# Will this change to a Trainium2 kernel pass its check?

The kernel runs 3 model parts in a row (falcon, hunyuan, whisper) on the 8 cores of one Trainium2 chip. It is written with Tile and Bass and kept as a source tree under src/, which a build step joins into one file. The check builds it, runs it in the instruction-level simulator with the race detector on, and compares the outputs with a reference. The source before the change passes.

## The change

~~~diff
--- a/src/falcon/down.py
+++ b/src/falcon/down.py
@@ -1,6 +1,6 @@
 from concourse import bass
 from src.common.base import ALU, BF, F32, P
-from src.common.evacuate import ACT
+from src.common.evacuate import ACT, DVE, copy
 from src.common.exchange import Move
 from src.common.handover import Rows
 from src.common.layout import KB
@@ -26,13 +26,15 @@
         pe = lambda: _matmuls(k, s, 0, acc, f0, 4)
         return f"{tag}.0.{f0}", mm_us(DC, 4), pe, [k.hid_ready[s][f0 // 4], k.ready_down[0][f0 // 4]]
     first, k.down_pe[s, 0] = k.plan.accumulate(bank, [step(f0) for f0 in range(0, KF, 4)], 50 + s, scope=tag)
-    op, done, last = k.ops(tag), k.own[s], k.down_pe[s, 0]
+    op, last = k.ops(tag), k.down_pe[s, 0]
     if s < NS - 1:
-        final = lambda: nc.vector.tensor_tensor(done[:], acc[:], rest[:], ALU.add)
+        final = lambda: nc.vector.tensor_tensor(k.own[s][:], acc[:], rest[:], ALU.add)
         return op(f"{tag}.final", {"dve": (0.1 + dve_us(DC), final)}, [last, *waits], 5, closes=[first])
     add = lambda: nc.vector.tensor_tensor(rest[:], acc[:], rest[:], ALU.add)
     added = op(f"{tag}.own", {"dve": (0.1 + dve_us(DC), add)}, [last, k.down_base[s]], 5, closes=[first])
-    final = lambda: nc.vector.tensor_copy(done[:], rest[:])
+    def final():
+        k.own.append(k.at("rest", [P, DC], BF, f"own{s}", plus=4 * KB))
+        nc.vector.tensor_copy(k.own[s][:], rest[:])
     return op(f"{tag}.final", {"dve": (dve_us(DC), final)}, [added, *waits], 60)
 def _plan_for_peer(k, s, i, bank, rest, waits):
     nc, tag = k.nc, f"down{s}"
@@ -62,7 +64,7 @@
     return _plan_own(k, s, "s1", rest, [got])
 def make_outbuf(k):
     k.outbuf = [Rows(k.at("outbuf", [P, 8, DC], BF, f"outbuf{s}", plus=8 * s * KB)) for s in range(NS)]
-    k.own = [k.at("own", [P, DC], BF, f"own{s}", plus=s * KB) for s in range(NS - 1)] + [k.outbuf[NS - 1][:, 0, :]]
+    k.own = [k.at("own", [P, DC], BF, f"own{s}", plus=s * KB) for s in range(NS - 1)]
 def plan_gather(k, s, ready):
     gather = lambda: k.outbuf[s].share(k.exchange, k.own[s][:], "all")
     k.here[s] = k.send(f"gather{s}", gather, [ready], 5, (10.0, 11.0, 14.0)[s])
@@ -70,6 +72,8 @@
     lanes = lambda rank, _: ALL_ENGINES if rank < 4 else FAR_ENGINES
     with k.nc.named_scope("gather3"):
         k.outbuf[NS - 1].to_rank0(k.exchange, k.own[NS - 1][:], lanes, group="sent")
+def put_last(k):
+    copy(k.nc, DVE, k.outbuf[NS - 1][:, 0, :], k.own[NS - 1][:])
 def store_ops(k, s):
     def store(g):
         row = (2 * s + g) * P
--- a/src/falcon/plan.py
+++ b/src/falcon/plan.py
@@ -61,7 +61,6 @@
             plan_store(k, s)
     plan_ahead(k, loaded)
     k.plan.run()
-    print('PLOG', [(round(a,2),round(b,2),e,n) for a,b,e,n in k.plan.log if b>225 and e in('pe','dve','act','pool','sp')])
 def store_last(k):
     with k.nc.named_scope("store3"):
         for _, rank in arms(k.tc, ENG.SP):
--- a/src/hunyuan/ahead.py
+++ b/src/hunyuan/ahead.py
@@ -50,7 +50,7 @@
             one = op(f"{tag}.{j}", {"pe": (0.3 if n else 0.65, pe)}, [one, silu, behind], 39, scope="h_mods")
         done.append(one)
         op(tag + ".sum", {"dve": (0.3, total)}, [one], 8, scope="h_mods")
-def plan_ahead(k, f, loaded, gather_last, store_last):
+def plan_ahead(k, f, loaded, put_last, gather_last, store_last):
     op, send = f.plan.op, f.plan.send
     f.plan.add_banks("tp", len(k.memory.banks["tp"]))
     alloc_stats(k)
@@ -89,9 +89,10 @@
     settled = f.settle("settle_parts", "all", f.copied[3, 3], 9.0, 8.5)
     loads = plan_loads(k, f, turned[NT // 2 - 1], settled)
     gained = plan_text_kv(k, op, loads["text"], settled)
-    opened = op("h_open", {"pool": (0.9, lambda: open_first(k, f.outbuf[3]))}, [f.finished, f.here[2], summed, settled], 4, scope="h_open")
+    opened = op("h_open", {"pool": (0.9, lambda: open_first(k, f.outbuf[3]))}, [f.added[3], f.here[2], summed, settled], 4, scope="h_open")
     shared = send("h_share", lambda: text_share(k), [opened, gained], 4, 8.0)
-    gathered = send("gather3", gather_last, [shared], 6, 8.0)
+    gathered = send("gather3", gather_last, [shared, f.finished], 6, 8.0)
+    op("h_put3", {"dve": (0.35, put_last)}, [opened, f.finished], 8, scope="gather3")
     def store():
         hold(k.nc.sync, k.Vall[:])
         store_last()
--- a/src/schedule.py
+++ b/src/schedule.py
@@ -1,7 +1,7 @@
 from src.common.exchange import Block
 from src.falcon import plan as falcon
 from src.falcon.context import Falcon
-from src.falcon.down import gather_last
+from src.falcon.down import gather_last, put_last
 from src.hunyuan import plan as hunyuan
 from src.hunyuan.ahead import plan_ahead, plan_mods, receive
 from src.hunyuan.context import Hunyuan
@@ -15,7 +15,7 @@
     falcon.up_to_gelu(f, lambda free: plan_mods(h, f, free))
     def ahead(*args):
         hunyuan.take_rows(h, f.outbuf, f.out)
-        return plan_ahead(h, *args, lambda: gather_last(f), lambda: falcon.store_last(f))
+        return plan_ahead(h, *args, lambda: put_last(f), lambda: gather_last(f), lambda: falcon.store_last(f))
     falcon.down_and_out(f, lambda: receive(h), lambda: hunyuan.plan_first(h), ahead)
     hunyuan.load_w_co(h)
     hunyuan.to_x1(h)
~~~

## Review

The change moves the last own block of falcon from outbuf[3] slot 0 into a new tile in a region called rest, and delays the copy into outbuf. What does src/falcon/down.py say about rest, own, outbuf and the final operation?

~~~text
$ cat -n src/falcon/down.py | sed -n '1,80p'
1	from concourse import bass
2	from src.common.base import ALU, BF, F32, P
3	from src.common.evacuate import ACT
4	from src.common.exchange import Move
5	from src.common.handover import Rows
6	from src.common.layout import KB
7	from src.common.planner import Later, act_us, dve_us, mm_us
8	from src.common.topology import ALL_ENGINES, FAR_ENGINES, NEAR_ENGINES, xor_index
9	from src.common.weights import Weight, rows_apart
10	from src.falcon.config import DC, KF, NS
11	def plan_load_w_down(k, i, deps, prio, pace=None):
12	    def cols_of_peer(t, n):
13	        cols = bass.ds(xor_index(k.core.on(k.nc.sync) % 4, i) * DC, DC)
14	        return rows_apart(k.ins["w_down"][t * P : (t + n) * P, cols])
15	    key = ("w_up1", "w_down1", "w_down2", "w_up0")[i]
16	    k.w_down[i] = w = Weight(k, key, cols_of_peer, KF, DC, 4, whole=True, name=f"w_down{i}")
17	    plain = lambda part: lambda: k.stream.plain(w.load(part))
18	    k.ready_down[i] = [k.load(f"w_down{i}.{part}", 0.5, plain(part), deps, prio=prio, pace=pace) for part in range(4)]
19	def _matmuls(k, s, i, acc, f0=0, count=KF):
20	    hid = lambda f: k.hid[s][:, f, :]
21	    return k.w_down[i].moving(k.nc, acc.opened()[:], hid, ts=range(f0, f0 + count))
22	def _plan_own(k, s, bank, rest, waits):
23	    nc, tag = k.nc, f"down{s}"
24	    acc = Later(lambda: k.acc(bank, (P, DC), name="down"))
25	    def step(f0):
26	        pe = lambda: _matmuls(k, s, 0, acc, f0, 4)
27	        return f"{tag}.0.{f0}", mm_us(DC, 4), pe, [k.hid_ready[s][f0 // 4], k.ready_down[0][f0 // 4]]
28	    first, k.down_pe[s, 0] = k.plan.accumulate(bank, [step(f0) for f0 in range(0, KF, 4)], 50 + s, scope=tag)
29	    op, done, last = k.ops(tag), k.own[s], k.down_pe[s, 0]
30	    if s < NS - 1:
31	        final = lambda: nc.vector.tensor_tensor(done[:], acc[:], rest[:], ALU.add)
32	        return op(f"{tag}.final", {"dve": (0.1 + dve_us(DC), final)}, [last, *waits], 5, closes=[first])
33	    add = lambda: nc.vector.tensor_tensor(rest[:], acc[:], rest[:], ALU.add)
34	    added = op(f"{tag}.own", {"dve": (0.1 + dve_us(DC), add)}, [last, k.down_base[s]], 5, closes=[first])
35	    final = lambda: nc.vector.tensor_copy(done[:], rest[:])
36	    return op(f"{tag}.final", {"dve": (dve_us(DC), final)}, [added, *waits], 60)
37	def _plan_for_peer(k, s, i, bank, rest, waits):
38	    nc, tag = k.nc, f"down{s}"
39	    op, name = k.ops(tag), f"{tag}.{i}"
40	    acc = Later(lambda: k.acc(bank, (P, DC), name="down"))
41	    part = k.at("part", [P, DC], BF, f"part{s}_{i}", plus=(3 * s + i - 1) * DC * 2)
42	    def section():
43	        in_ = acc.open()[:]
44	        reads = [k.hid[s][:], k.w_down[i].chunks[0][0][:]]
45	        k.drain.run(f"down{s}_{i}", reads, [(lambda: _matmuls(k, s, i, acc), acc[:], ACT, part[:], part[:], in_)])
46	    k.down_pe[s, i] = a = op(name, {"pe": (mm_us(DC, KF), section)}, [*k.hid_ready[s], *k.ready_down[i]], 50 + s, opens=bank)
47	    b = op(name + ".copy", {"act": (act_us(DC), lambda: None)}, [a], 9, closes=[a])
48	    def plan(rank):
49	        return [Move.of(ALL_ENGINES if i == 1 else NEAR_ENGINES, part[:], [(rank ^ i, k.recv[s][:, i - 1, :])])]
50	    lag = 3.0 if s < NS - 1 else 21.0
51	    k.copied[s, i] = b
52	    c = k.send(name + ".send", lambda: k.exchange.deliver(plan, "all", [k.recv[s][:, i - 1, :]]), [b], 8, lag)
53	    add = lambda: nc.vector.tensor_tensor(rest[:], rest[:], k.recv[s][:, i - 1, :], ALU.add)
54	    return op(name + ".add", {"dve": (dve_us(DC), add)}, [c, *waits], 50 + s)
55	def plan_down(k, s):
56	    nc, tag = k.nc, f"down{s}"
57	    rest = k.at("rest", [P, DC], F32, f"rest{s}", plus=s * 2 * KB)
58	    add = lambda: nc.vector.tensor_tensor(rest[:], k.x2[s][:], k.b_down[:], ALU.add)
59	    k.down_base[s] = got = k.ops(tag)(f"{tag}.base", {"dve": (0.6, add)}, [k.hid_ready[s][0]], 50 + s)
60	    for i, bank in ((1, "acc"), (2, "s0"), (3, "acc")):
61	        k.added[s] = got = _plan_for_peer(k, s, i, bank, rest, [got])
62	    return _plan_own(k, s, "s1", rest, [got])
63	def make_outbuf(k):
64	    k.outbuf = [Rows(k.at("outbuf", [P, 8, DC], BF, f"outbuf{s}", plus=8 * s * KB)) for s in range(NS)]
65	    k.own = [k.at("own", [P, DC], BF, f"own{s}", plus=s * KB) for s in range(NS - 1)] + [k.outbuf[NS - 1][:, 0, :]]
66	def plan_gather(k, s, ready):
67	    gather = lambda: k.outbuf[s].share(k.exchange, k.own[s][:], "all")
68	    k.here[s] = k.send(f"gather{s}", gather, [ready], 5, (10.0, 11.0, 14.0)[s])
69	def gather_last(k):
70	    lanes = lambda rank, _: ALL_ENGINES if rank < 4 else FAR_ENGINES
71	    with k.nc.named_scope("gather3"):
72	        k.outbuf[NS - 1].to_rank0(k.exchange, k.own[NS - 1][:], lanes, group="sent")
73	def store_ops(k, s):
74	    def store(g):
75	        row = (2 * s + g) * P
76	        return lambda: k.outbuf[s].store(k.nc.sync, k.out[row : row + P, :], 4 * g, 4)
77	    return [store(g) for g in range(2)]
78	def plan_store(k, s):
79	    ops = enumerate(store_ops(k, s))
80	    lag = 2.5 if s < NS - 2 else 5.5
~~~

The lines of down.py showed gather_last sending k.own[NS-1] to rank 0 with group sent, and the store operations reading outbuf. How does src/falcon/plan.py order down_and_out, finished, added, here, and the last store?

~~~text
$ cat -n src/falcon/plan.py | sed -n '1,80p'
1	from src.common.base import BF, ENG, P
2	from src.common.exchange import Block
3	from src.common.layout import KB
4	from src.common.norms import RowStats
5	from src.common.topology import arms
6	from src.falcon.attention import plan_attention, plan_exchange_mix
7	from src.falcon.config import DC, KD, NB, NS
8	from src.falcon.constants import plan_constants, plan_zero_scores
9	from src.falcon.down import make_outbuf, plan_down, plan_gather, plan_load_w_down, plan_store, store_ops
10	from src.falcon.ln1 import plan_ln1_qkv
11	from src.falcon.oproj import plan_ln2, plan_loads_o, plan_o_proj
12	from src.falcon.up import plan_load_w_up, plan_up
13	def up_to_gelu(k, plan_more):
14	    k.w_up, k.ready_up, k.w_down, k.ready_down = {}, {}, {}, {}
15	    k.hid, k.hid_ready, k.up_read = {}, {}, {}
16	    k.h_mid = k.at("h", [P, 8, KD // 4 * P], BF, "h_mid", plus=8 * KB)
17	    k.h_in = k.at("h_in", [P, 8, KD // 2 * P], BF)
18	    k.mix_in = [k.at("mix_in", [P, 8, 2, P], BF, f"mix_in{s}", plus=s * 4 * KB) for s in range(NS)]
19	    k.h2 = [k.at("h2", [P, 4, 4, P], BF, f"h2_{s}", plus=s * 4 * KB) for s in range(NS)]
20	    k.st2 = [k.keep(f"st2_{s}", [P, 4, 6]) for s in range(NS)]
21	    k.stats2 = [RowStats(k.st2[s][:], k.keep(f"ln2_sums{s}", [P, 3])) for s in range(NS)]
22	    k.exchange.open(Block([k.h_mid, k.h_in, *k.mix_in, *k.h2, *k.st2], 21))
23	    plan_constants(k)
24	    plan_zero_scores(k)
25	    plan_ln1_qkv(k)
26	    plan_loads_o(k)
27	    k.junk = [(k.at("junk", [P, 512], BF, f"junk{n}", plus=n * KB), None) for n in range(2)]
28	    mix_src = [k.at("mix_src", [P, 2, 2, P], BF, f"mix_src{s}", plus=s * KB) for s in range(NS)]
29	    mixed = [plan_attention(k, j, mix_src[j // 2]) for j in range(NB)]
30	    sent = [plan_exchange_mix(k, s, mix_src[s], mixed[2 * s : 2 * s + 2]) for s in range(NS)]
31	    stats = [plan_o_proj(k, s, sent[s]) for s in range(NS)]
32	    k.h2_in = [plan_ln2(k, s, stats[s]) for s in range(NS)]
33	    qkv = lambda b: [k.k_done[b], k.q_done[b], k.v_done[b], k.v_done[b + 1]]
34	    plan_load_w_up(k, 0, k.x_read, 1.3, pace=k.k_done[4])
35	    plan_load_w_up(k, 2, [*k.x2_ready, k.x_done[1]], 1.4, pace=k.k_done[4])
36	    plan_load_w_up(k, 3, qkv(0) + qkv(2), 1.5, pace=k.k_done[4])
37	    plan_load_w_up(k, 1, qkv(4) + qkv(6), 1.6)
38	    for s in range(NS):
39	        after = [k.last_exp]
40	        if s:
41	            after.append(k.settle(f"settle_h2_{s - 1}", f"h2_{s - 1}", k.h2_in[s - 1], 8.0, 8.5))
42	        plan_up(k, s, [k.h2_in[s], k.o_done[2]], after)
43	    plan_load_w_down(k, 2, mixed, 1.7, pace=k.hid_ready[1][1])
44	    plan_load_w_down(k, 1, qkv(6), 1.8, pace=k.hid_ready[2][1])
45	    plan_load_w_down(k, 3, k.up_read[3][0:1], 1.9)
46	    plan_load_w_down(k, 0, k.up_read[3][1:2], 2.0)
47	    plan_more(mixed)
48	    k.plan.run()
49	def down_and_out(k, receive, plan_first, plan_ahead):
50	    k.exchange.close()
51	    make_outbuf(k)
52	    k.recv = [k.at("recv", [P, 3, DC], BF, f"recv{s}", plus=s * 3 * KB) for s in range(NS)]
53	    tiles = receive()
54	    k.exchange.open(Block([*k.recv, *k.outbuf[: NS - 1], *tiles], 3 * NS + NS + len(tiles)))
55	    loaded = k.load("guest", *plan_first(), [k.up_read[3][3]], prio=70)
56	    k.here, k.stored, k.down_base, k.down_pe, k.copied, k.added = {}, {}, {}, {}, {}, {}
57	    for s in range(NS):
58	        k.finished = plan_down(k, s)
59	        if s < NS - 1:
60	            plan_gather(k, s, k.finished)
61	            plan_store(k, s)
62	    plan_ahead(k, loaded)
63	    k.plan.run()
64	    print('PLOG', [(round(a,2),round(b,2),e,n) for a,b,e,n in k.plan.log if b>225 and e in('pe','dve','act','pool','sp')])
65	def store_last(k):
66	    with k.nc.named_scope("store3"):
67	        for _, rank in arms(k.tc, ENG.SP):
68	            if rank == 0:
69	                for store in store_ops(k, NS - 1):
70	                    store()
~~~

src/falcon/plan.py showed finished as the down3 result and outbuf opened only for slots before NS-1; outbuf[3] opens in open_first. The diff changes the dependencies of h_open, gather3 and a new h_put3 in src/hunyuan/ahead.py. Which operations surround them in that file, and what does open_first open?

~~~text
$ cat -n src/hunyuan/ahead.py | sed -n '79,135p'
79	    turned = {}
80	    for t0 in range(0, NT, 2):
81	        steps, deps, tag = turn_steps(k, t0, t0 + 1), [mod, *applied[t0:t0 + 2]], f"turn{t0}"
82	        turned[t0 // 2] = []
83	        for n in range(0, len(steps), 2):
84	            (pe, us, emit), (engine, us_out, out) = steps[n:n + 2]
85	            first = op(f"{tag}.{n}", {pe: (us, emit)}, deps, 52.5 + 0.1 * t0, opens="tp", scope="h_" + tag)
86	            done = op(f"{tag}.{n}.out", {engine: (us_out, out)}, [first], 4, closes=[first], scope="h_" + tag)
87	            turned[t0 // 2].append(done)
88	    heads_out = plan_qkv(k, f, op, turned, bias)
89	    settled = f.settle("settle_parts", "all", f.copied[3, 3], 9.0, 8.5)
90	    loads = plan_loads(k, f, turned[NT // 2 - 1], settled)
91	    gained = plan_text_kv(k, op, loads["text"], settled)
92	    opened = op("h_open", {"pool": (0.9, lambda: open_first(k, f.outbuf[3]))}, [f.finished, f.here[2], summed, settled], 4, scope="h_open")
93	    shared = send("h_share", lambda: text_share(k), [opened, gained], 4, 8.0)
94	    gathered = send("gather3", gather_last, [shared], 6, 8.0)
95	    def store():
96	        hold(k.nc.sync, k.Vall[:])
97	        store_last()
98	    op("h_store3", {"sp": (3.5, store)}, [gathered, loads["w_cq"]], 70)
99	    plan_late(k, op, loads["text"], summed)
100	    plan_attention(k, op, send, f.plan.add_banks, heads_out, k.last_mm, opened)
101	def open_first(k, outbuf):
102	    k.Kall = k.keep("Kall", [128, 8, 2, M_TXT], BF, "early")
103	    k.Vall = k.keep("Vall", [128, 8, 2, 2, E + 1], BF, "early")
104	    k.mixg = [k.keep(f"mixg{hf}", [HALF, 8, SL], BF, "early") for hf in range(2)]
105	    k.exchange.open(Block([k.Kall, k.Vall, *k.mixg, outbuf], 6))
106	def plan_late(k, op, loaded, mods):
107	    (pe, us, emit), (dve, us_out, out) = late_vector_steps(k, "tp")
108	    a = op("h_late", {pe: (us, emit)}, [loaded], 63, opens="tp", scope="h_late")
109	    b = op("h_late.out", {dve: (us_out, out)}, [a], 8, closes=[a], scope="h_late")
110	    finish = lambda: mod_bias(k, k.modT, k.vecT[:, 0:4 * KT])
111	    op("h_late.mods", {"dve": (0.15, finish)}, [b, mods], 8, scope="h_late")
112	def plan_text_kv(k, op, loaded, settled):
113	    at = lambda name, engine, us, emit, deps, prio, **kw: op(
114	        f"h_text.{name}", {engine: (us, emit)}, deps, prio, scope="h_text", **kw)
115	    memory = at("alloc", "dve", 0.1, lambda: alloc_text(k), [settled], 4)
116	    turned, normed = [], []
117	    for g in range(2):
118	        tp = Later(lambda: k.bank("tp", [128, 4, 256], BF, name="ttp"))
119	        a = at(f"turn{g}", "pe", 0.55, lambda g=g, tp=tp: text_turn(k, g, tp.open()), [loaded, memory], 59, opens="tp")
120	        turned.append(at(f"turned{g}", "dve", 0.65, lambda g=g, tp=tp: text_turned(k, g, tp), [a], 5, closes=[a]))
121	    for i in range(2):
122	        kv, cell = Later(lambda: k.bank("tp", [128, 2, SL], F32, name="kv")), {}
123	        def scale(i=i, cell=cell):
124	            cell["ss"] = rms_scale(k, k.kz[i][:])
125	        a = at(f"kv{i}", "pe", 1.45, lambda i=i, kv=kv: text_kv(k, i, kv.open()), turned, 59, opens="tp")
126	        b = at(f"bias{i}", "dve", 0.6, lambda i=i, kv=kv: text_bias(k, i, kv), [a], 5, closes=[a])
127	        c = at(f"rms{i}", "act", 0.9, scale, [b], 5)
128	        normed.append(at(f"norm{i}", "dve", 0.3, lambda i=i, cell=cell: rms_apply(k, k.kz[i][:], cell["ss"], k.kn[i][:]), [c], 5))
129	    tq = Later(lambda: k.bank("tp", [128, 2, 2, 128], BF, name="tkn"))
130	    a = at("gain", "pe", 0.3, lambda: text_gain(k, tq.open()), normed, 59, opens="tp")
131	    return at("gained", "act", 0.75, lambda: text_gained(k, tq), [a], 5, closes=[a])
132	def plan_loads(k, f, turned, settled):
133	    def w_o():
134	        k.wo = square(k, "w_o", lambda src: rows_along(src, KT))
135	        k.stream.section("w_o", [k.wo.loads()])
~~~

The lines of down.py showed rest{s} placed at plus s*2 KB as F32, so rest2 starts at 4 KB, the offset where the new own3 lies. Where does src/common/layout.py place rest, and which regions lie beside or over it?

~~~text
$ cat -n src/common/layout.py | sed -n '1,80p'
1	KB = 1024
2	END = 207 * KB + 512
3	SHARED = (209920, END)
4	FALCON = dict(
5	    w_up0=0, w_up1=16 * KB,
6	    x_late=0,
7	    h_in=16 * KB,
8	    w_o=32 * KB,
9	    mix_in=48 * KB,
10	    outbuf=32 * KB,
11	    own=76 * KB,
12	    h2=64 * KB,
13	    x2=80 * KB,
14	    mix_src=88 * KB,
15	    x=92 * KB, xn=100 * KB, h=108 * KB, w_qkv=124 * KB, v=148 * KB, ka=153 * KB, qa=161 * KB, pt=169 * KB,
16	    mix=181 * KB, junk=182 * KB,
17	    w_up2=92 * KB, w_up3=108 * KB, w_down1=124 * KB, w_down2=140 * KB, recv=156 * KB, part=168 * KB,
18	    rest=181 * KB,
19	)
20	FALCON_KEPT = [(189 * KB, SHARED[0])]
21	FALCON_BANKS = dict(acc=(0, 1), s0=(2,), s1=(3,), st=(4,), pv=(6, 7))
22	R4 = 0
23	R0 = R4 + 24640
24	R5 = R0 + 32768
25	E1 = R5 + 13824
26	R2 = E1 + 21440
27	R1 = R2 + 34144
28	R3 = R1 + 30976
29	E2 = R3 + 16896
30	E3 = E2 + 23904
31	HUNYUAN = dict(
32	    wmodA=156 * KB, wmodB=167 * KB, cond=180 * KB, silt=180 * KB + 352, sil=180 * KB + 384, part66=180 * KB + 416,
33	    mods=R2, bm01r=R2 + 11264, wqkv=R2 + 16896, bqkvr=R2 + 28512, hrows=R2 + 29920,
34	    bqkv=R2 - 1056, sq=R2 - 1568, ss=R2 - 1184, hT=R2, zn=R2 + 30048, z=R3 + 5632,
35	    w_o=R1, w_cq=R0, w_co=R2, qT=R4, kT=R4 + 3072, V=R4 + 6144, pt=R4 + 8288, mix=R4 + 22112,
36	    memx=R3, wckv=R5 + 8192,
37	    p=R4, cpt=R4 + 4096, mix2=R4 + 7168, mix2T=R4 + 9984, q2=R4 + 12096, x2b=R4 + 13632, csq=R4 + 15744,
38	    qc=R5, cT=R5 + 3072, x2rows=R5 + 5184, rall=R5 + 8000, x2tok=R5 + 11072, cAll=R3,
39	    w_up=R1, part=R1 + 16896, w_down=R0, hid=R0 + 22528,
40	    t4=R4, o=R4 + 5632, xb=R4 + 7168, u3=R4 + 17856, recv0=R1 + 25344, outg0=R1 + 28160, recv=R2, outg=R2 + 16896,
41	)
42	EARLY = [(E1, R2 - 1568), (E2, E3)]
43	HUNYUAN_KEPT = [(E3, SHARED[0])]
44	HUNYUAN_BANKS = dict(
45	    condT=(5,), modps=(6, 7), b01ps=(5,), bqkvps=(6,), turnh=(4,),
46	    tp=(4, 5, 6, 7),
47	    e=(0, 2),
48	    xot=(1, 2), mxt=(3,), acc=(0, 1, 2),
49	    cacc=(0, 1), cs=(3, 4, 7, 3, 0, 1, 4, 7), css=(2,), ctp=(5,), cpv=(6,), m2t=(2,), coacc=(0, 1, 7),
50	    mean=(3,), var=(4,), gps=(6,), bps=(5,), xps=(6, 7),
51	    up=(0, 1, 2, 3, 4, 5), dn=(6, 7, 6, 0, 1, 2) + (0, 1) * 6,
52	)
53	WHISPER = dict(
54	    mem0=R1 + 16896, mem1=R1 + 19456, mem2=R1 + 22016,
55	    memT=R1, w_up=R0, w_down=R2, w_coO=R0 + 22528, w_coC=R0 + 25088,
56	)
57	WHISPER_EARLY = [(E1, R2), (E2, E3), (R4 + 9280, R4 + 17856)]
58	WHISPER_BESIDE = [(R3, E2), (R1 + 7680, R1 + 16896), (R5, R5 + 11072), (R4 + 17856, R0), (R0 + 31744, R5),
59	                  (R0 + 16896, R0 + 22528), (R2 + 16896, R2 + 19712)]
60	WHISPER_BEHIND = [(R1 + 16896, R1 + 25344), (R0 + 26368, R0 + 31744), (R0 + 12800, R0 + 16896), (R4, R4 + 9280),
61	                  (R2 + 12800, R2 + 16896), (R2 + 19712, R1)]
62	WHISPER_KEPT = WHISPER_BESIDE + WHISPER_BEHIND
63	WHISPER_BANKS = dict(
64	    lnA=(5,), hT=(7, 5), b_qkv=(2,), xres=(3,), qk=(6,), v=(7,),
65	    qkT=(5,), qkcT=(7,), s=(6, 5, 7), sPT=(6,), smix=(5,),
66	    ahead=(2, 0, 1), memT=(0, 1), kv=(2, 3, 4), kv_late=(6, 7),
67	    x=(5, 6), gram=(7,),
68	    cqrows=(0,), cqgb=(5,), cq=(7,), cqT=(7,), cqcT=(5,),
69	    cs=(0, 3), PT=(0, 3, 1, 4), norm=(0,), co=(2,), coc=(5,),
70	    upgb=(4,), x2t=(7,), up=(0, 1, 2, 3, 4), dn=(7, 5, 0), ln3=(6,), red=(4,),
71	)
72	def _apart(what, spans):
73	    spans = sorted(spans)
74	    for (_, end), (start, _) in zip(spans, spans[1:]):
75	        assert end <= start, (what, end, start)
76	def _of(places, **sizes):
77	    return [(places[key], places[key] + size) for key, size in sizes.items()]
78	def check():
79	    for kept in (FALCON_KEPT, HUNYUAN_KEPT + EARLY, WHISPER_KEPT + WHISPER_EARLY):
80	        _apart("spans of a layer", kept + [SHARED])
~~~

Hazards named: own3 at 181+4 KB shares bytes with rest2 and lies inside the EARLY span E2 to E3 of src/common/layout.py; outbuf[3] slot 0 is now written after opening; gather3 may meet other counts. How does src/common/exchange.py count and order opens and sends?

~~~text
$ cat -n src/common/exchange.py | sed -n '1,80p'
1	from concourse import bass
2	from contextlib import ExitStack
3	from typing import NamedTuple, Sequence
4	from src.common.base import CHIP, NC
5	from src.common.topology import address_of, arms, mask_of, reaching
6	class Block(NamedTuple):
7	    tiles: list
8	    slots: int
9	class Move(NamedTuple):
10	    lanes: Sequence
11	    pieces: list
12	    @staticmethod
13	    def of(lanes, src, to):
14	        return Move(lanes, [(src, to)])
15	def arrivals(plan, rank):
16	    moves = [move for sender in range(NC) for move in plan(sender)]
17	    return sum(len(m.lanes) for m in moves if any(to == rank for _, dsts in m.pieces for to, _ in dsts))
18	class Group:
19	    def __init__(self, slot):
20	        self.slot, self.due, self.sources = slot, dict.fromkeys(range(NC), 0), {r: [] for r in range(NC)}
21	    def sent(self, rank, count, aps):
22	        self.due[rank] += count
23	        self.sources[rank] += aps
24	class Exchange:
25	    def __init__(self, tc, stack):
26	        self.tc, self.nc = tc, tc.nc
27	        self.cc = self.block = None
28	        stack.push(self._leave)
29	    def _leave(self, failed, *_):
30	        if failed is None:
31	            self.close()
32	    def open(self, block):
33	        self.close()
34	        self.block = ExitStack()
35	        opened = self.tc.collective(replica_groups=CHIP, sems=block.slots, shared_outs=[t[:] for t in block.tiles])
36	        self.cc = self.block.enter_context(opened)
37	        self.slots, self.groups = list(self.cc.sems), {}
38	    def close(self):
39	        if self.block is not None:
40	            for name in self.groups:
41	                self.settle(name)
42	            self.block.close()
43	        self.block = None
44	    def slot(self):
45	        return self.slots.pop(0)
46	    def _group(self, name):
47	        if name is None:
48	            return None, {}
49	        if name not in self.groups:
50	            self.groups[name] = Group(self.slot())
51	        return self.groups[name], dict(local_sem=self.groups[name].slot)
52	    def broadcast(self, out, src, group=None, alone=False, **pattern):
53	        slot = self.slot()
54	        group, local = self._group(group)
55	        count = self.cc.remote_dma_broadcast_einops(out, src, remote_sem=slot, **pattern, **local)
56	        for rank in range(NC) if group else ():
57	            group.sent(rank, self.nc.gpsimd.remote_dma_broadcast_local_sem_inc, [src])
58	        self.cc.wait_inc(slot, count, acquire=[out], block_collective=alone)
59	    def send(self, slot, plan, group=None, then=None, engines=()):
60	        group, local = self._group(group)
61	        seen = set()
62	        for arm, rank in arms(self.tc, *engines):
63	            taken, moves, sources = 0, [], []
64	            for lanes, pieces in plan(rank):
65	                mask = mask_of(lanes)
66	                assert not mask & taken, (rank, lanes)
67	                taken |= mask
68	                aimed = []
69	                for src, dsts in pieces:
70	                    to = [(dst, address_of(arm, core, lanes)) for core, dst in dsts]
71	                    aimed.append(([src], [bass.Dst(dst, rid=pa.rid, pnc=pa.pnc, write_sem=slot.sem) for dst, pa in to]))
72	                    sources.append(src)
73	                if len(aimed) == 1:
74	                    moves.append(bass.RemoteDMATransfer(dma_engine_mask=mask, srcs=aimed[0][0], dsts=aimed[0][1]))
75	                else:
76	                    how = dict(pieces=aimed, alu_op=bass.HOSTGEN_ALU_COPY)
77	                    moves.append(bass.RemoteDMATransfer(dma_engine_mask=mask, **how))
78	            if moves:
79	                self.cc.remote_dma_fused(moves, **local)
80	            if rank not in seen and group:
~~~

The layout lines gave E2 to E3 as an EARLY span, and rest at 181 KB lies inside it. Which tiles of src/hunyuan are taken from the early frame, and what are their sizes?

~~~text
$ grep -rnE 'early"|M_TXT =|^(E|D|HALF|SL|KT|NT|H|[A-Z_, ]+) = |frames|early=' src/hunyuan
src/hunyuan/cross.py:34:    k.memT = k.keep("memT", [128, 8, M_TXT], BF, "early")
src/hunyuan/cross.py:35:    k.kz, k.kn = ([k.keep(f"{name}{i}", [128, 2, E], dtype, "early") for i in range(2)] for name, dtype in (("kz", F32), ("kn", BF)))
src/hunyuan/cross.py:36:    k.kc = k.keep("kc", [128, 2, M_TXT], BF, "early")
src/hunyuan/cross.py:37:    k.vc = k.keep("vc", [128, 2, 2, E + 1], BF, "early")
src/hunyuan/config.py:2:T, D, H, E = 768, 1408, 16, 88
src/hunyuan/config.py:3:KT = D // 128
src/hunyuan/config.py:4:NT = T // 128
src/hunyuan/config.py:5:M_TXT, D_TXT = 256, 1024
src/hunyuan/config.py:6:HID = 6144 // 8
src/hunyuan/config.py:7:HT = HID // 128
src/hunyuan/config.py:8:SL = D // 8
src/hunyuan/config.py:9:OWN = T // 8
src/hunyuan/config.py:10:HALF = OWN // 2
src/hunyuan/config.py:11:SCALE = 0.106600358
src/hunyuan/config.py:12:EPS = 1e-6
src/hunyuan/plan.py:32:    k.x1T = k.keep("x1T", [128, KT, OWN], F32, "early")
src/hunyuan/plan.py:33:    k.x1b = k.keep("x1b", [128, KT, OWN], BF, "early")
src/hunyuan/plan.py:34:    k.mixT = k.keep("mixT", [128, KT, OWN], BF, "early")
src/hunyuan/plan.py:35:    k.u = k.ring("u", [128, 4, OWN], F32, 2, "early")
src/hunyuan/mod.py:6:HALVES = ((slice(0, 128), slice(0, 1)), (slice(0, 48), slice(1, 2)))
src/hunyuan/attention.py:16:WARM = 7
src/hunyuan/attention.py:17:PARTS = (range(0, 512), range(512, T))
src/hunyuan/ahead.py:102:    k.Kall = k.keep("Kall", [128, 8, 2, M_TXT], BF, "early")
src/hunyuan/ahead.py:103:    k.Vall = k.keep("Vall", [128, 8, 2, 2, E + 1], BF, "early")
src/hunyuan/ahead.py:104:    k.mixg = [k.keep(f"mixg{hf}", [HALF, 8, SL], BF, "early") for hf in range(2)]
src/hunyuan/context.py:7:        memory = Memory(program.arena, HUNYUAN, HUNYUAN_KEPT, HUNYUAN_BANKS, early=EARLY)
src/hunyuan/oproj.py:17:    k.xown = k.keep("xown", [OWN, D], BF, "early")
~~~

down.py imports from src/common/planner.py. How does the planner order operations on one engine, and does a lower prio number go first?

~~~text
$ cat -n src/common/planner.py | sed -n '1,80p'
1	from src.common.ordering import under, wait_for
2	def mm_us(n, count=1):
3	    return count * max(n / 1950.0 + 0.0005, 0.026)
4	def act_us(n, scaled=False):
5	    return (0.27 if scaled else 0.18) + n / 1200.0
6	def dve_us(n, rate=1):
7	    return 0.07 + n / (960.0 * rate)
8	SEM_US = 0.12
9	class Op:
10	    __slots__ = ("name", "ways", "deps", "prio", "opens", "closes", "lag", "end", "seq", "engine", "last", "pace")
11	    def __init__(self, name, ways, deps, prio, opens, closes, lag, seq, pace):
12	        self.name, self.ways, self.prio, self.lag = name, ways, prio, lag
13	        self.opens = (opens,) if isinstance(opens, str) else opens or ()
14	        self.closes = [c if isinstance(c, tuple) else (c, c.opens[0]) for c in closes]
15	        self.deps = [d for d in (*deps, pace) if d is not None]
16	        self.seq, self.end, self.engine, self.last, self.pace = seq, None, None, None, pace
17	class Later:
18	    def __init__(self, make):
19	        self.make, self.tile = make, None
20	    def open(self):
21	        self.tile = self.make()
22	        return self.tile
23	    def opened(self):
24	        return self.open() if self.tile is None else self.tile
25	    def __getitem__(self, key):
26	        return self.tile[key]
27	class Planner:
28	    def __init__(self, tc, exchange, banks):
29	        self.tc, self.nc, self.exchange, self.ops = tc, tc.nc, exchange, []
30	        self.clock = {"sp": 0.9}
31	        self.slots, self.turn, self.log = {}, {}, []
32	        for tag, n in banks.items():
33	            self.add_banks(tag, n)
34	    def add_banks(self, tag, n):
35	        self.slots[tag], self.turn[tag] = [0.0] * n, 0
36	    def op(self, name, ways, deps=(), prio=0, opens=None, closes=(), lag=SEM_US, pace=None, scope=None):
37	        if scope:
38	            ways = {engine: (us, under(self.nc, scope, emit)) for engine, (us, emit) in ways.items()}
39	        one = Op(name, ways, deps, prio, opens, list(closes), lag, len(self.ops), pace)
40	        self.ops.append(one)
41	        return one
42	    def accumulate(self, tag, steps, prio, after=None, scope=None):
43	        first = prev = None
44	        for name, us, emit, deps in steps:
45	            opens = tag if first is None else None
46	            prev = self.op(name, {"pe": (us, emit)}, [prev or after, *deps], prio, opens=opens, scope=scope)
47	            first = first or prev
48	        return first, prev
49	    def load(self, name, mbytes, emit, deps=(), prio=0, pace=None):
50	        return self.op(name, {"sp": (mbytes / 0.29, emit)}, deps, prio, lag=2.3, pace=pace)
51	    def send(self, name, emit, deps, prio, lag):
52	        return self.op(name, {"pool": (0.5, emit)}, deps, prio, lag=lag, scope=name)
53	    def settle(self, name, group, sent, us, prio):
54	        a = self.op(name + ".wait", {name: (us, lambda: None)}, [sent], lag=0.0)
55	        return self.op(name, {"pool": (0.1, lambda: self.exchange.settle(group))}, [a], prio, scope=name)
56	    def _start(self, o, eng):
57	        ready = 0.0
58	        for d in o.deps:
59	            ready = max(ready, d.end + (d.lag if d.engine != eng else 0.0))
60	        for tag in o.opens:
61	            slot = self.slots[tag][self.turn[tag]]
62	            if slot is None:
63	                return None
64	            ready = max(ready, slot)
65	        return max(ready, self.clock.get(eng, 0.0))
66	    def _pick(self, avail):
67	        first, able = {}, {}
68	        for o in avail:
69	            found = [(s + cost, s, eng) for eng, (cost, _) in o.ways.items() if (s := self._start(o, eng)) is not None]
70	            if found:
71	                _, start, eng = min(found)
72	                able.setdefault(eng, []).append((start, o))
73	                first[eng] = min(first.get(eng, start), start)
74	        assert able, "planner: every available op waits for a PSUM bank, such as " + avail[0].name
75	        eng = min(first, key=first.get)
76	        start, o = min(
77	            ((start, o) for start, o in able[eng] if start <= first[eng] + 0.02), key=lambda so: (so[1].prio, so[1].seq)
78	        )
79	        return o, eng, start
80	    def run(self):
~~~

Exchange.open closes the former block and opens a collective over shared_outs, which now includes outbuf[3] before its slot 0 is written. What do deliver, to_rank0 and settle acquire, and for which ranks?

~~~text
$ cat -n src/common/exchange.py | sed -n '79,130p'
79	                self.cc.remote_dma_fused(moves, **local)
80	            if rank not in seen and group:
81	                group.sent(rank, bin(taken).count("1"), sources)
82	            seen.add(rank)
83	            if then:
84	                then(rank)
85	    def deliver(self, plan, group, aps):
86	        slot, due = self.slot(), [arrivals(plan, rank) for rank in range(NC)]
87	        assert len(set(due)) == 1, due
88	        self.send(slot, plan, group)
89	        self.arrived(slot, due[0], aps)
90	    def pair(self, moves, group):
91	        by_parity = [moves(0), moves(1)]
92	        share = 16 // len(by_parity[0])
93	        def plan(rank):
94	            return [
95	                Move(range(n * share, (n + 1) * share), [(src, [(rank ^ flip, dst)]) for dst, src in pieces])
96	                for n, (flip, pieces) in enumerate(by_parity[rank % 2])
97	            ]
98	        self.deliver(plan, group, [dst for parity in by_parity for _, pieces in parity for dst, _ in pieces])
99	    def to_rank0(self, place, src, lanes=reaching, group=None, own=False, then=None, engines=()):
100	        slot = self.slot()
101	        senders = range(0 if own else 1, NC)
102	        def plan(rank):
103	            return [Move.of(lanes(rank, 0), src, [(0, place(rank))])] if rank in senders else []
104	        def arrived(rank):
105	            if rank == 0:
106	                self.arrived(slot, arrivals(plan, 0), [place(r) for r in senders])
107	                if then:
108	                    then()
109	        self.send(slot, plan, group, arrived, engines)
110	    def arrived(self, slot, count, aps):
111	        self.cc.wait_inc(slot, count, acquire=aps)
112	    def settle(self, name):
113	        group = self.groups[name]
114	        due, group.due = group.due, dict.fromkeys(range(NC), 0)
115	        if not any(due.values()):
116	            return
117	        sources, group.sources = group.sources, {r: [] for r in range(NC)}
118	        if len(set(due.values())) == 1:
119	            every = []
120	            for ap in (ap for r in range(NC) for ap in sources[r]):
121	                if not any(ap is one for one in every):
122	                    every.append(ap)
123	            self._settled(group, due[0], every)
124	            return
125	        for _, rank in arms(self.tc):
126	            if due[rank]:
127	                self._settled(group, due[rank], sources[rank])
128	    def _settled(self, group, count, aps):
129	        self.cc.wait_inc(group.slot, count, acquire_for_writing=aps, block_collective=True)
~~~

The config lines gave M_TXT 256, D 1408, E 88, so the sizes of early tiles can be summed. When are x1T, x1b and mixT of src/hunyuan/plan.py taken, relative to gather3?

~~~text
$ cat -n src/hunyuan/plan.py | sed -n '1,75p'
1	from src.common.base import ACTF, ALU, BF, F32
2	from src.common.evacuate import spread
3	from src.common.exchange import Block
4	from src.common.handover import Rows
5	from src.common.weights import Weight, rows_apart
6	from src.hunyuan.config import D, E, H, HALF, HID, HT, KT, NT, OWN, SL
7	from src.hunyuan.context import warm_pe
8	from src.hunyuan.cross import (
9	    alloc_cross, co_part, cq_group, cq_norm, cross_scores, cross_turn, cross_values, turn_mix2,
10	)
11	from src.hunyuan.ffn import alloc_ffn, prepare_up, up_first, up_second
12	from src.hunyuan.norm2 import centre, deviation, gate_registers, own_gate, residual_rows, split_mods
13	from src.hunyuan.oproj import o_group, residual_base, square, turn_mix
14	from src.hunyuan.qkv import plan_wqkv
15	from src.hunyuan.vectors import plan_early_vectors
16	def plan_first(k):
17	    plan = [plan_early_vectors(k), plan_wqkv(k)]
18	    return 1.6, lambda: k.stream.section("hunyuan", plan)
19	def take_rows(k, outbuf, stored):
20	    k.x = [outbuf[t // 2].view(D, 4 * (t % 2), 4) for t in range(NT)]
21	    k.x_stored = stored
22	def load_w_co(k):
23	    k.stream.after_arrival("w_co", [], k.mixg[1][:])
24	    k.stream.section("w_cq", [k.wcq[1].loads()])
25	    k.wco = square(k, "w_co", rows_apart)
26	    k.stream.section("w_co", [k.wco.loads()])
27	def to_x1(k):
28	    nc = k.nc
29	    nc.scalar.preload_act_table_set("natural_log_exp_and_others")
30	    gate_registers(k)
31	    k.xpT = k.keep("xpT", [128, KT, OWN])
32	    k.x1T = k.keep("x1T", [128, KT, OWN], F32, "early")
33	    k.x1b = k.keep("x1b", [128, KT, OWN], BF, "early")
34	    k.mixT = k.keep("mixT", [128, KT, OWN], BF, "early")
35	    k.u = k.ring("u", [128, 4, OWN], F32, 2, "early")
36	    residual_base(k)
37	    turn_mix(k, 0)
38	    warm_pe(k, 6, 7)
39	    turn_mix(k, 1)
40	    for g in range(0, KT, 4):
41	        o_group(k, g)
42	def to_x2(k, load_next):
43	    nc = k.nc
44	    k.rstd = k.keep("rstd", [128, OWN])
45	    k.qc = k.at("qc", [E, H, OWN], BF)
46	    k.cT = k.at("cT", [128, 2, KT, HALF], BF)
47	    k.x2rows = k.at("x2rows", [OWN, D], BF)
48	    k.rall = k.at("rall", [128, 8, OWN], F32)
49	    k.x2tok = k.at("x2tok", [128, NT, SL], BF)
50	    k.cAll = [k.at("cAll", [128, 8, KT, HALF], BF, plus=8448 * hf) for hf in range(2)]
51	    k.recv = [k.at("recv0", [128, 8, SL], BF)]
52	    k.outg = [Rows(k.at("outg0", [128, 8, SL], BF))]
53	    k.exchange.open(Block([*k.cAll, k.rall, k.x2tok, k.recv[0], k.outg[0]], 8))
54	    k.x2T = k.xpT
55	    split_mods(k)
56	    alloc_cross(k)
57	    q2 = [cq_group(k, 0), cq_group(k, 1)]
58	    cq_norm(k, 0, q2[0])
59	    p, pt = [cross_scores(k, 0)], []
60	    q2.append(cq_group(k, 2))
61	    cq_norm(k, 1, q2[1])
62	    p.append(cross_scores(k, 1))
63	    q2.append(cq_group(k, 3))
64	    cq_norm(k, 2, q2[2])
65	    pt.append(cross_turn(k, 0, p[0]))
66	    k.wup = Weight(k, "w_up", rows_apart(k.ins["w_up"]), KT, HID, 3)
67	    load_next()
68	    k.stream.plain(*k.wup.loads())
69	    p.append(cross_scores(k, 2))
70	    cross_values(k, 0, pt[0])
71	    cq_norm(k, 3, q2[3])
72	    pt.append(cross_turn(k, 1, p[1]))
73	    p.append(cross_scores(k, 3))
74	    cross_values(k, 1, pt[1])
75	    pt.append(cross_turn(k, 2, p[2]))
~~~

The planner lines showed that the start time and then prio choose the next operation. Does run emit in time order, and does closing a bank gate the next opener, so that down2.final precedes down3.0 on bank s1?

~~~text
$ cat -n src/common/planner.py | sed -n '80,135p'
80	    def run(self):
81	        waits, users, avail, held = {}, {}, [], {}
82	        for o in self.ops:
83	            pending = [d for d in o.deps if d.end is None]
84	            for d in pending:
85	                users.setdefault(d, []).append(o)
86	            if pending:
87	                waits[o] = len(pending)
88	            else:
89	                avail.append(o)
90	        self.ops = []
91	        while avail:
92	            o, eng, start = self._pick(avail)
93	            avail.remove(o)
94	            for tag in o.opens:
95	                turn = self.turn[tag]
96	                held[o, tag], self.slots[tag][turn] = turn, None
97	                self.turn[tag] = (turn + 1) % len(self.slots[tag])
98	            cost, emit = o.ways[eng]
99	            o.engine, o.end = eng, start + cost
100	            self.clock[eng] = o.end
101	            self.log.append((start, o.end, eng, o.name))
102	            o.last = emit()
103	            if o.pace:
104	                wait_for(self.tc, o.last, o.pace.last, "pacing")
105	            for opener, tag in o.closes:
106	                assert (opener, tag) in held, f"planner: {o.name} closes {opener.name}, which holds no bank"
107	                self.slots[tag][held.pop((opener, tag))] = o.end + SEM_US
108	            for u in users.get(o, ()):
109	                waits[u] -= 1
110	                if not waits[u]:
111	                    del waits[u]
112	                    avail.append(u)
113	        assert not waits, "planner: unreachable ops, such as " + next(iter(waits)).name
114	def in_order(words, jobs):
115	    for word in words.split():
116	        jobs[word[0]](*map(int, word[1:]))
117	class Background:
118	    def __init__(self, stream, units, clash, mark):
119	        self.stream, self.units, self.clash, self.mark = stream, units, clash, mark
120	        self.evacuate, self.pending = None, ""
121	        self.loads = []
122	    def run(self, names, load=True):
123	        for name in names.split():
124	            assert not self.clash(self.pending, name), (self.pending, name)
125	            with self.stream.nc.named_scope("bg_" + name):
126	                after = self.units.pop(name)()
127	            self.settle()
128	            self.evacuate, self.pending = after, name
129	            if self.loads and load:
130	                self.stream.behind([self.loads.pop(0)], self.mark())
131	    def settle(self):
132	        if self.evacuate:
133	            self.evacuate()
134	        self.evacuate, self.pending = None, ""
~~~

The early tiles x1T and x1b of to_x1 follow down_and_out and likely reach own3, while group sent is settled when the exchange closes. Exchange._settled hands sources to wait_inc as acquire_for_writing. Where do the docs speak of acquire_for_writing, local_sem and shared_outs?

~~~text
$ grep -rnE 'acquire_for_writing|local_sem|shared_outs' docs
(library or docs, not printed)
~~~

The docs grep pointed to docs/trainium-docs/programming-models/02-tile.md line 319 on sends with local_sem. Settle of sent comes later, in to_x2. Does that page say whether Tile reorders a use of an old tile traced after a newer tile's first write forward, or stops with a deadlock?

~~~text
$ grep -rnE 'Deadlock detected|reorder|trace order|out of order|list schedul|priority|program order|released? (when|at|after|by)|release.*tile' docs/trainium-docs/programming-models/02-tile.md
(library or docs, not printed)
~~~

02-tile.md line 110 says Tile keeps dependencies rather than trace order, and line 246 that a release depends on all accessors of the tile, so a settle on Pool traced after x1T can likely run before its write. The scheduler's own code was not read. What does the check on the changed kernel give?

## Verdict

1. The change puts down3's result in own3 at 181+4 KB, opens the next block after added[3], sends own3 and copies it to outbuf[3] slot 0 in h_put3. Before, slot 0 itself was written before h_open.
2. own3 over rest2 (4 KB, down.py 57): bank s1 has one slot (layout.py 21). planner.py 60 to 64 and 105 to 107 hold down3.0 until down2.final, which reads rest2, is emitted. Closed.
3. Missing own[3]: gather3 and h_put3 depend on finished, whose emission appends it. Closed.
4. Slot 0 against arrivals: exchange.py 101 to 106 has ranks 1 to 7 send to their own slots. Closed by bytes.
5. Weightiest: x1T and x1b (plan.py 32, 33) are early tiles that likely reach own3, while its sends are settled only at the open in to_x2 (plan.py 53). Between engines Tile keeps dependencies, not trace order, so x1T and x1b likely wait for that Pool settle, which needs neither. A refusal as a cycle stays open, since the scheduler code was not read.
6. Result: passes.

Forecast: passes.

## The check

~~~text
tile_stack_falcon_hunyuan_whisper.py: 52 modules, 3678 lines
Relative error of output 0 in the simulator: 4.741e-03
Relative error of output 1 in the simulator: 5.486e-03
Relative error of output 2 in the simulator: 7.072e-03
1 passed
~~~

## What the pass rests on

The check passed, so x1T and x1b over own3 raised no cycle at the build and no race in the run. Which lines of lib/concourse/bass_interp.py tell how the simulator judges an overwrite of a source in flight?

~~~text
$ grep -rnE 'retire|in flight|RaceCondition|source.*overwrit|overwrit.*source' lib/concourse/bass_interp.py
(library or docs, not printed)
~~~

The library grep pointed to lib/concourse/bass_interp.py line 1549.

~~~text
$ cat -n lib/concourse/bass_interp.py | sed -n '1525,1600p'
(library or docs, not printed)
~~~

Where in src/falcon/down.py does gather_last stand with group sent, and does it stand once?

~~~text
$ grep -rnE 'own\[|own\.append|group="sent"|def gather_last|put_last' src
src/hunyuan/ahead.py:53:def plan_ahead(k, f, loaded, put_last, gather_last, store_last):
src/hunyuan/ahead.py:95:    op("h_put3", {"dve": (0.35, put_last)}, [opened, f.finished], 8, scope="gather3")
src/hunyuan/oproj.py:19:    rows = [(k.xown[16 * t:16 * t + 16, :], src[t, own, :, 0:D].rearrange("o j n -> (o j) n")) for t in range(NT)]
src/hunyuan/oproj.py:28:        turn(nc, [(tp[:, m - m0, :], k.xown[:, block(m)]) for m in range(m0, m1)], k.ident)
src/whisper/project.py:19:    own = lambda m, i: k.own[:, m, i : i + 1]
src/whisper/project.py:28:    return res, scaled, k.own[:, :, gain], final
src/whisper/vectors.py:94:        return lambda: copy(nc, DVE, k.own[:], ps[:])
src/schedule.py:4:from src.falcon.down import gather_last, put_last
src/schedule.py:18:        return plan_ahead(h, *args, lambda: put_last(f), lambda: gather_last(f), lambda: falcon.store_last(f))
src/common/layout.py:98:    down.append((R2 + 19712, R2 + 33792))
src/falcon/down.py:16:    k.w_down[i] = w = Weight(k, key, cols_of_peer, KF, DC, 4, whole=True, name=f"w_down{i}")
src/falcon/down.py:18:    k.ready_down[i] = [k.load(f"w_down{i}.{part}", 0.5, plain(part), deps, prio=prio, pace=pace) for part in range(4)]
src/falcon/down.py:21:    return k.w_down[i].moving(k.nc, acc.opened()[:], hid, ts=range(f0, f0 + count))
src/falcon/down.py:27:        return f"{tag}.0.{f0}", mm_us(DC, 4), pe, [k.hid_ready[s][f0 // 4], k.ready_down[0][f0 // 4]]
src/falcon/down.py:31:        final = lambda: nc.vector.tensor_tensor(k.own[s][:], acc[:], rest[:], ALU.add)
src/falcon/down.py:36:        k.own.append(k.at("rest", [P, DC], BF, f"own{s}", plus=4 * KB))
src/falcon/down.py:37:        nc.vector.tensor_copy(k.own[s][:], rest[:])
src/falcon/down.py:46:        reads = [k.hid[s][:], k.w_down[i].chunks[0][0][:]]
src/falcon/down.py:48:    k.down_pe[s, i] = a = op(name, {"pe": (mm_us(DC, KF), section)}, [*k.hid_ready[s], *k.ready_down[i]], 50 + s, opens=bank)
src/falcon/down.py:60:    add = lambda: nc.vector.tensor_tensor(rest[:], k.x2[s][:], k.b_down[:], ALU.add)
src/falcon/down.py:69:    gather = lambda: k.outbuf[s].share(k.exchange, k.own[s][:], "all")
src/falcon/down.py:71:def gather_last(k):
src/falcon/down.py:74:        k.outbuf[NS - 1].to_rank0(k.exchange, k.own[NS - 1][:], lanes, group="sent")
src/falcon/down.py:75:def put_last(k):
src/falcon/down.py:76:    copy(k.nc, DVE, k.outbuf[NS - 1][:, 0, :], k.own[NS - 1][:])
src/falcon/constants.py:39:            nc.vector.tensor_copy(own[:], ab[:, :, bass.ds(first, n)])
src/falcon/ln1.py:101:        at = plan_turn(k, tag, xn, normed, lambda d: own[:, d, :], gains, prio, (("s0", "act"),))
src/falcon/ln1.py:103:            k.exchange.broadcast(into[:], own[:].rearrange("p d t -> p (d t)"), tag, repeat="R p f -> S p R f")
~~~

gather_last stands once in src/falcon/down.py with group sent at line 74. With own3 struck from that group's sources alone, is an overwrite of own3 reported?

The choice that carries the change is that gather3 lists own3 among the sources of group sent, so that the settle in exchange.py names own3 in acquire_for_writing and x1T or x1b on its bytes waits for the sends of ranks 1 to 7 to finish reading. The patch strikes own3 from the sources and keeps the count. The writes of the early tiles should then be unordered with the DMA read of own3: a data race.

~~~diff
--- a/src/falcon/down.py
+++ b/src/falcon/down.py
@@ -71,7 +71,10 @@
 def gather_last(k):
     lanes = lambda rank, _: ALL_ENGINES if rank < 4 else FAR_ENGINES
     with k.nc.named_scope("gather3"):
-        k.outbuf[NS - 1].to_rank0(k.exchange, k.own[NS - 1][:], lanes, group="sent")
+        src = k.own[NS - 1][:]
+        k.outbuf[NS - 1].to_rank0(k.exchange, src, lanes, group="sent")
+        for aps in k.exchange.groups["sent"].sources.values():
+            aps[:] = [ap for ap in aps if ap is not src]
 def put_last(k):
     copy(k.nc, DVE, k.outbuf[NS - 1][:, 0, :], k.own[NS - 1][:])
 def store_ops(k, s):
~~~

Data race: the simulator should stop with a RaceCondition on a core other than rank 0, between the gather3 send's read of own3 and a write of x1T or x1b on its bytes.

~~~text
tile_stack_falcon_hunyuan_whisper.py: 52 modules, 3681 lines
E   concourse.bass_interp.WorkerRaceCondition: Worker process crashed during simulation: 2 (exit code 1), 3 (exit code 1), 4 (exit code 1), 5 (exit code 1), 6 (exit code 1), 7 (exit code 1), 8 (exit code 1)
E   Worker 2 raised bass_rust.RaceCondition: Single-core race (core 1)
E   WRITE(x1b_555_12525) without proper synchronization with prior op READ(own3_465_11213) that updates collective_18_88 to 72, but this WRITE only waited on collective_18_88 >= 24. The prior op reads the source of core 1's remote-DMA group 35: 1 of 1 directions arrived; core 0 semaphore 145: arrival value 32, this WRITE is ordered after 16 (semaphore values counted in increments since the start of the program). The prior op is SDMA packets on hostgen queue block 1 (after this core's REBASE #1) engines 0,1,2,3,4,5,6,7,8,9,10,11,12,13,14,15 (#35 on engine 0).
E   Prior Instruction I-11270 :  PL RemoteDMAHostgenTriggerAnt wait:S[monotonic_255]>=R[Pool_monotonic_255_cnt] out=[dt.bfloat16@outbuf3_298_6804_set+512:[[4096, 128], [1, 512]]] in=[dt.bfloat16@own3_465_11213_set:[[512, 128], [1, 512]]] local_sem_update=SyncUpdate(sync_type='semaphore', id=143, ant_name='collective_18_88', update_mode='sem-add-imm', update_value=16, update_reg=None) dma_engine_masks=[65535] alu_ops=[0] n_srcs=[1] n_dsts=[1] dst_core_ids=[4] dst_routing_ids=[0] dst_write_sems=[145] dst_write_sem_names=['collective_20_88'] src_core_ids=[256] src_read_sems=[256] src_read_sem_names=['']  layer=timed_kernel/gather3/gather3
E   Current Instruction I-12629 : ACT TensorCopy wait:S[DVE_88]>=370 out=[dt.bfloat16@x1b_555_12525_set:[[1056, 128], [1, 384]]] in=[dt.float32@x1T_554_12524_set:[[1056, 128], [1, 384]]]  update:S[Activation_88]++1 layer=timed_kernel/hunyuan_oproj__o_group0
E   Prior READ AP: PhysicalAccessPattern(ap=[[512, 128], [1, 512]], offset=0, dtype=dt.bfloat16, dynamic_ap_info=None, memref='own3_465_11213', memsetref='own3_465_11213_set', shape_register=None, bass_ap=None)
E   Current WRITE AP: PhysicalAccessPattern(ap=[[1056, 128], [1, 384]], offset=0, dtype=dt.bfloat16, dynamic_ap_info=None, memref='x1b_555_12525', memsetref='x1b_555_12525_set', shape_register=None, bass_ap=None)
E   Shadow view of prior READ:2130
E   Shadow view of current WRITE:2550
E   Prior Instruction Traceback:
E     File "test_sim_stack_falcon_hunyuan_whisper.py", line 1161, in test_tile_stack_falcon_hunyuan_whisper
E       _rtest()
E     File "test_sim_stack_falcon_hunyuan_whisper.py", line 867, in test_tile_stack_falcon_hunyuan_whisper
E       _ret = tile_stack_falcon_hunyuan_whisper_kernel(tc, ins, outs)
E     File "src/main.py:12, in tile_stack_falcon_hunyuan_whisper_kernel
E       schedule__run(common_context__Program(tc, ins, outs, stack))
E     File "src/schedule.py:19, in schedule__run
E       falcon_plan__down_and_out(f, lambda: hunyuan_ahead__receive(h), lambda: hunyuan_plan__plan_first(h), ahead)
E     File "src/falcon/plan.py:63, in falcon_plan__down_and_out
E       k.plan.run()
E     File "src/common/planner.py:102, in run
E       o.last = emit()
E     File "src/common/ordering.py:12, in run
E       return emit()
E     File "src/schedule.py:18, in <lambda>
E       return hunyuan_ahead__plan_ahead(h, *args, lambda: falcon_down__put_last(f), lambda: falcon_down__gather_last(f), lambda: falcon_plan__store_last(f))
E     File "src/falcon/down.py:75, in falcon_down__gather_last
E       k.outbuf[falcon_config__NS - 1].to_rank0(k.exchange, src, lanes, group="sent")
E     File "src/common/handover.py:11, in to_rank0
E       exchange.to_rank0(lambda rank: self.tile[:, rank, cut], src, lanes, **how)
E     File "src/common/exchange.py:109, in to_rank0
E       self.send(slot, plan, group, arrived, engines)
E     File "src/common/exchange.py:79, in send
E       self.cc.remote_dma_fused(moves, **local)
E     File "concourse/tile.py", line 1191, in remote_dma_fused
E     File "concourse/bass.py", line 778, in checked
E   Current Instruction Traceback:
E     File "test_sim_stack_falcon_hunyuan_whisper.py", line 1161, in test_tile_stack_falcon_hunyuan_whisper
...
E     File "src/common/evacuate.py:4, in common_evacuate__copy
E       return nc.scalar.copy(out=out, in_=in_) if engine == common_evacuate__ACT else nc.vector.tensor_copy(out, in_)
E   caused by RuntimeError: in instruction I-12629: OpDebugInfo(OpDebugInfoData { op_name: None, tensorizer_id: None, filename: Some("tile_stack_falcon_hunyuan_whisper.py"), lineno: Some(231), bass_funcname: Some("common_evacuate__copy"), kernel_name: Some("test_tile_stack_falcon_hunyuan_whisper:timed_kernel/hunyuan_oproj__o_group0"), 
E   (The other workers' errors are in this exception's `raised`, and on stderr.)
1 failed
~~~

## Why

In src/falcon/down.py the change places own3 at rest plus 4 KB and sends it in gather3 with group "sent". Exchange.settle in src/common/exchange.py hands that group's sources on as acquire_for_writing, and the changed kernel passed. With own3 struck from the sources and the count kept, worker 2 raised a RaceCondition: the ACT copy into x1b in o_group of src/hunyuan/oproj.py had waited for collective_18_88 >= 24, while the send's read of own3 brings it to 72. The printed race names x1b, so x1T is not shown apart. The runs do not isolate h_put3 before h_store3, or the reuse of rest2's bytes.

In these runs, gather3's source held while it stood among the sources that the settle of "sent" names, and own3 raced with a later tile on its bytes once struck from them with the count unchanged.

Read before the verdict: src/falcon/down.py:1-80, src/falcon/plan.py:1-80, src/hunyuan/ahead.py:79-135, src/common/layout.py:1-80, src/common/exchange.py:1-80, src/common/planner.py:1-80, src/common/exchange.py:79-130, src/hunyuan/plan.py:1-75, src/common/planner.py:80-135.
